# Will this change to a Trainium2 kernel pass its check?

The kernel runs 3 model parts in a row (retnet, t5enc, opt) on the 8 cores of one Trainium2 chip. It is written with Tile and Bass and kept as a source tree under src/, which a build step joins into one file. The check builds it, runs it in the instruction-level simulator with the race detector on, and compares the outputs with a reference. The source before the change passes.

## The change

~~~diff
--- a/src/opt/steps.py
+++ b/src/opt/steps.py
@@ -45,11 +45,14 @@
     L.net = Net(L.plan, L.block)
     make_plan(L)
     L.plan.trace(L.tc)
+def finish(L):
+    L.exchange.finish()
+    seen_by_sync(L.tc, L.exchange.counted, L.stream.counted)
 STEPS = {
     "tiles": lambda L: L.allocate(), "consts": state.constants, "late_consts": state.late_constants,
     "vectors": loads.load_vectors, "columns": state.turn_vectors,
     **{f"w_{key}": lambda L, key=key: L.w[key, 0].load_now() for key in "qkvo"},
-    "open": open_block, "close": lambda L: L.exchange.close(), "finish": lambda L: L.exchange.finish(),
+    "open": open_block, "close": lambda L: L.exchange.close(), "finish": finish,
     "table": lambda L: L.nc.scalar.preload_act_table_set("natural_log_exp_and_others"),
     "n": norm.normalize, "t": norm.turn_first, "plan": run_plan,
 }
--- a/src/schedule.py
+++ b/src/schedule.py
@@ -7,9 +7,9 @@
 from src.t5enc import plan as t5enc_plan
 from src.t5enc import steps as t5enc
 RETNET_TO_T5ENC = (
-    ("retnet", "hold"), ("t5enc", "load_attention"), ("retnet", "D1 D2 D3 D4 E5 close"),
-    ("t5enc", "gains x0 x1 x2 r0 k0,0 q0,0 k1,0 q1,0 x3"), ("retnet", "S0 S1 S2 S3"), ("t5enc", "x4 x5"),
-    ("retnet", "S4 S5"), ("t5enc", "load_out load_ffn r1 k0,1 open_first"),
+    ("retnet", "hold"), ("t5enc", "load_attention"), ("retnet", "D1 D2 D3 D4"), ("t5enc", "gains x0"),
+    ("retnet", "E5 close"), ("t5enc", "x1 x2 kp0,0 r0 ke0,0 q0,0 k1,0 q1,0 x3"), ("retnet", "S0 S1 S2 S3"),
+    ("t5enc", "x4 x5"), ("retnet", "S4 S5"), ("t5enc", "load_out load_ffn kp0,1 r1 ke0,1 open_first"),
 )
 keep_apart(
     retnet_plan.PLACES, "hr wdn wdn3 x1 x1_early hidT",
--- a/src/t5enc/plan.py
+++ b/src/t5enc/plan.py
@@ -33,5 +33,5 @@
         ("lo", 32, 2), ("ssown", 4 * HALF), ("ssall0", 4 * HALF), ("nmax", 32, 4), ("rsum", 32, 4)),
     within=(0, CONSTANTS),
 )
-SETS = {"acc": (7, 6), "turned": (4, 5), "down": (5, 6)}
+SETS = {"acc": (7, 6), "turned": (4, 5), "R": (3, 2), "down": (5, 6)}
 
--- a/src/t5enc/qkv.py
+++ b/src/t5enc/qkv.py
@@ -1,13 +1,20 @@
 from src.common.hw import ALU, KT, OWN, P
 from src.common.pe import Sum, times_rows
 from src.t5enc.config import HALF, TH
-def project_kq(L, which, pair, h):
+def _sum_kq(L, which, pair, h):
     weights = {"k": L.wk, "q": L.wq}[which]
-    evacuate = {"k": _evacuate_k, "q": _evacuate_q}[which]
     cols = slice(h * HALF, (h + 1) * HALF)
     mine = slice(pair * P, (pair + 1) * P)
-    total = Sum(L, which, [P, HALF], KT, lambda kt: (weights[:, kt, mine], L.xT[:, kt, cols]), "acc")
-    return total.chunks(4, 0.79, lambda ps: evacuate(L, ps, pair, h))
+    return Sum(L, which, [P, HALF], KT, lambda kt: (weights[:, kt, mine], L.xT[:, kt, cols]), "acc")
+def _evacuate(L, which, ps, pair, h):
+    {"k": _evacuate_k, "q": _evacuate_q}[which](L, ps, pair, h)
+def project_kq(L, which, pair, h):
+    return _sum_kq(L, which, pair, h).chunks(4, 0.79, lambda ps: _evacuate(L, which, ps, pair, h))
+def multiply_k(L, pair, h):
+    L.early[pair, h] = _sum_kq(L, "k", pair, h)
+    L.early[pair, h].run()
+def finish_k(L, pair, h):
+    _evacuate(L, "k", L.early[pair, h].ps, pair, h)
 def _evacuate_k(L, ps, pair, h):
     cols = slice(h * HALF, (h + 1) * HALF)
     L.nc.vector.tensor_tensor(out=L.kT[:, pair, cols], in0=ps[:], in1=L.R[:, cols], op=ALU.mult)
--- a/src/t5enc/start.py
+++ b/src/t5enc/start.py
@@ -33,7 +33,7 @@
     ms = L.tile("ms", [P, TH], F32, slot=1)
     mean_square(nc, ms[:], L.ss[:, cols], EPS, 1.0)
     rsqrt_pow(nc, L.rstd[:, cols], ms[:], L.minus_half)
-    spread(L, split_rstd(L, L.rstd[:, cols], h), L.R[:, h * HALF : (h + 1) * HALF], "acc")
+    spread(L, split_rstd(L, L.rstd[:, cols], h), L.R[:, h * HALF : (h + 1) * HALF], "R")
 def split_rstd(L, rstd, slot=0):
     hi, lo = (L.tile(name, [P, TH], slot=slot) for name in ("hi", "lo"))
     split(L.nc, hi[:], lo[:], rstd)
--- a/src/t5enc/steps.py
+++ b/src/t5enc/steps.py
@@ -25,7 +25,7 @@
     def __init__(self, program):
         super().__init__(program, "t5enc", 1, PLACES, SETS)
         self.fill = Fillers()
-        self.PT, self.y1, self.sq, self.gu = {}, {}, {}, {}
+        self.early, self.PT, self.y1, self.sq, self.gu = {}, {}, {}, {}, {}
     def inlet(self):
         self.x = self.tile("x", [P, CORES, TT, OWN])
         self.xs = self.tile("xs", [P, TT, OWN])
@@ -61,6 +61,7 @@
     "gains": start.turn_gains, "x": start.take, "r": start.statistics,
     "k": lambda L, pair, h: now(L, qkv.project_kq(L, "k", pair, h)),
     "q": lambda L, pair, h: now(L, qkv.project_kq(L, "q", pair, h)),
+    "kp": qkv.multiply_k, "ke": qkv.finish_k,
     "addk": lambda L, pair, h: L.fill.add(qkv.project_kq(L, "k", pair, h)),
     "addq": lambda L, pair, h: L.fill.add(qkv.project_kq(L, "q", pair, h)),
     "addv": lambda L, tt: L.fill.add(qkv.project_v(L, tt)),
~~~

## Review

The change reorders steps within the RetNet-to-T5 transition, gives the R spread its own PSUM set, splits the k projection, and adds a seen_by_sync call in finish. Which names does src/opt/steps.py import, and what do its finish and open_block lines do?

~~~text
$ cat -n src/opt/steps.py | sed -n '1,75p'
1	from src.common.hw import CORES, P
2	from src.common.order import seen_by_sync
3	from src.opt import loads, norm, state
4	from src.opt.attention import attention
5	from src.opt.config import CHUNKS, LAYERS, READERS, WINDOWS
6	from src.opt.mlp import down, up
7	from src.opt.net import Net
8	from src.opt.outproj import out_proj
9	from src.opt.qkv import qkv
10	from src.opt.sums import combine
11	def store(L, c, n, arrived):
12	    dst = L.output.out[c * P : (c + 1) * P, :].rearrange("t (b q i f) -> t i q b f", b=2, q=CORES // 2, i=2)[:, n]
13	    src = L.h[c][:].rearrange("p s (q b) i f -> p (s q) b i f", b=2)[:, :, :, n]
14	    emit = lambda: [L.output.copy(dst[:, :, b], src[:, :, b], engine) for b, engine in enumerate(("sync", "scalar"))]
15	    L.plan.add(f"store.1.{c}.{n}", "SP", 0.6, [arrived], emit, lat=2.0)
16	def see_what_is_over(L, op):
17	    emit = lambda: seen_by_sync(L.tc, L.exchange.counted, L.stream.counted)
18	    L.plan.add("seen", "SP", 3.0, [op], emit)
19	def make_plan(L):
20	    w, prev = L.w, [None] * CHUNKS
21	    h_ready = [[]] * CHUNKS
22	    for layer in range(LAYERS):
23	        if layer:
24	            start, end = WINDOWS["qkvo", 1]
25	            for n, key in enumerate("qkvo"):
26	                window = [start + (end - start) * k / 4 for k in (n, n + 1)]
27	                w[key, layer].plan(window, L.users["prompt"])
28	        done = [qkv(L, layer, c, h_ready[c]) for c in range(CHUNKS)]
29	        w["up", layer].plan(WINDOWS["up", layer], L.users["qkvo", 0] if layer else ())
30	        mixed = [attention(L, layer, c, done) for c in range(CHUNKS)]
31	        post = [out_proj(L, layer, c, mixed[c], prev[c]) for c in range(CHUNKS)]
32	        hids = [up(L, layer, c, post[c][0]) for c in range(CHUNKS)]
33	        w["down", layer].plan(WINDOWS["down", layer], L.users["up", 0] if layer else ())
34	        if layer:
35	            see_what_is_over(L, hids[-1][0][-1])
36	        partials = [down(L, layer, c, hids[c], post[c][1]) for c in range(CHUNKS)]
37	        sums = [combine(L, layer, c, *partials[c]) for c in range(CHUNKS)]
38	        h_ready, prev = [gathered for gathered, _ in sums], [biased for _, biased in sums]
39	    for c in range(CHUNKS):
40	        for n, arrived in enumerate(sums[c][0]):
41	            store(L, c, n, arrived)
42	def open_block(L):
43	    L.block = L.exchange.open(L.received(), sems=READERS + 45, stream="opt", readers=READERS)
44	def run_plan(L):
45	    L.net = Net(L.plan, L.block)
46	    make_plan(L)
47	    L.plan.trace(L.tc)
48	STEPS = {
49	    "tiles": lambda L: L.allocate(), "consts": state.constants, "late_consts": state.late_constants,
50	    "vectors": loads.load_vectors, "columns": state.turn_vectors,
51	    **{f"w_{key}": lambda L, key=key: L.w[key, 0].load_now() for key in "qkvo"},
52	    "open": open_block, "close": lambda L: L.exchange.close(), "finish": lambda L: L.exchange.finish(),
53	    "table": lambda L: L.nc.scalar.preload_act_table_set("natural_log_exp_and_others"),
54	    "n": norm.normalize, "t": norm.turn_first, "plan": run_plan,
55	}
~~~

Imports cover seen_by_sync, and a "seen" task already calls it inside the plan at lines 16-18. How does src/schedule.py order the whole run, and which keep_apart rules guard RetNet against t5enc and what follows opt's finish?

~~~text
$ cat -n src/schedule.py | sed -n '1,80p'
1	from src.common.arena import banks_apart, keep_apart
2	from src.common.steps import run
3	from src.opt import plan as opt_plan
4	from src.opt import steps as opt
5	from src.retnet import plan as retnet_plan
6	from src.retnet import steps as retnet
7	from src.t5enc import plan as t5enc_plan
8	from src.t5enc import steps as t5enc
9	RETNET_TO_T5ENC = (
10	    ("retnet", "hold"), ("t5enc", "load_attention"), ("retnet", "D1 D2 D3 D4 E5 close"),
11	    ("t5enc", "gains x0 x1 x2 r0 k0,0 q0,0 k1,0 q1,0 x3"), ("retnet", "S0 S1 S2 S3"), ("t5enc", "x4 x5"),
12	    ("retnet", "S4 S5"), ("t5enc", "load_out load_ffn r1 k0,1 open_first"),
13	)
14	keep_apart(
15	    retnet_plan.PLACES, "hr wdn wdn3 x1 x1_early hidT",
16	    t5enc_plan.PLACES, "x xs xT wk wq wv Z kT qT v junk ones flip gv gv2 gT gT2 ms rstd hi lo")
17	banks_apart(retnet_plan.SETS, "out", t5enc_plan.SETS, "turned acc")
18	T5ENC_TO_OPT = (
19	    ("opt", "tiles vectors"), ("t5enc", t5enc.LAST), ("opt", "w_q w_k table columns0 columns1"),
20	    ("t5enc", "D0 D1 D2 hold_rows"), ("opt", "w_v w_o consts n0"), ("t5enc", "close"), ("opt", "open"),
21	    ("t5enc", "D3"), ("opt", "t0 n1"), ("t5enc", "D4"), ("opt", "t1 n2"), ("t5enc", "D5,0,2 D5,1,2"),
22	    ("opt", "t2 late_consts"),
23	)
24	keep_apart(
25	    t5enc_plan.PLACES, "hidall1 hidall1_last wd x1res yown late_rows more_rows last_rows", opt_plan.PLACES,
26	    "rows xn_full w0 h m mix hid stats res1 bias mask eps bn mv rstd first_gb first_gb32 vrow vcol own_gb own_gb32")
27	banks_apart(t5enc_plan.SETS, "down", opt_plan.SETS, "acc t")
28	ORDER = (
29	    ("retnet", "begin"), ("retnet", retnet.ATTENTION), ("retnet", retnet.FFN),
30	    ("t5enc", "tiles load_gains"), ("retnet", retnet.LAST),
31	    *RETNET_TO_T5ENC,
32	    ("t5enc", t5enc.ATTENTION), ("t5enc", t5enc.FFN),
33	    *T5ENC_TO_OPT,
34	    ("opt", "plan finish close"),
35	)
36	def trace(layers):
37	    steps = {"retnet": retnet.STEPS, "t5enc": t5enc.STEPS, "opt": opt.STEPS}
38	    for name, order in ORDER:
39	        run(layers[name], order, steps[name])
~~~

What does seen_by_sync emit, and on which counters?

~~~text
$ cat -n src/common/order.py | sed -n '1,80p'
1	from concourse import mybir
2	SYNC = mybir.DependencyInfo(mybir.DependencyClass.Sync, mybir.DependencyReason.DATA)
3	def instruction(one):
4	    return one if isinstance(one, mybir.Instruction) else one.ins
5	def after(tc, later, earlier, reason):
6	    tc.add_manual_dep(instruction(later), instruction(earlier).name, SYNC, reason=reason)
7	def after_all(tc, later, earlier, reason):
8	    for one in earlier:
9	        after(tc, later, one, reason)
10	def engine_waits(tc, engine, sem, count, name):
11	    with tc.tile_critical(name=name, done={}):
12	        engine.wait_ge(sem, count)
13	def seen_by_sync(tc, *marks):
14	    here = tc.nc.sync.nop()
15	    for mark in marks:
16	        after_all(tc, here, mark.values(), "ahead of the kernel's end")
17	    return here
~~~

The banks_apart call on line 17 of src/schedule.py names turned and acc but not R, and seen_by_sync issues one sync nop with a dependency on each mark. Which SETS, banks_apart and PSUM placement lines exist over the whole of src/?

~~~text
$ grep -rnE 'SETS|banks_apart|psum|PSUM|bank' src
src/retnet/start.py:57:    v, g = ([L.bank(n, [P, DV]) for _ in FIRST] for n in "vg")
src/retnet/start.py:58:    qk = [L.bank("qk", [P, 4, P]) for _ in range(2)]
src/retnet/project.py:10:            L.qk_ps[b] = L.bank("qk", [P, 4, P])
src/retnet/plan.py:40:SETS = {"any": tuple(range(8)), "out": (0, 1, 2, 3)}
src/retnet/steps.py:7:from src.retnet.plan import PLACES, SETS
src/retnet/steps.py:20:        super().__init__(program, "retnet", 0, PLACES, SETS)
src/retnet/attention.py:12:    L.st_ps[b] = [L.bank("scores", [P, 4, P]) for _ in range(0, b + 1, 4)]
src/retnet/start_pe.py:64:        L, bank = self.L, self.qk[0]
src/retnet/start_pe.py:73:            one = self.nc.tensor.matmul(bank[:, 0, k : k + 1], row, col, start=True, stop=True)
src/retnet/start_pe.py:74:        move = lambda room: self.nc.vector.tensor_copy(out=L.cols[:], in_=bank[:, 0, 0 : 2 * NJ + 1])
src/schedule.py:1:from src.common.arena import banks_apart, keep_apart
src/schedule.py:17:banks_apart(retnet_plan.SETS, "out", t5enc_plan.SETS, "turned acc")
src/schedule.py:27:banks_apart(t5enc_plan.SETS, "down", opt_plan.SETS, "acc t")
src/common/arena.py:35:def banks_apart(held, held_sets, early, early_sets):
src/common/arena.py:36:    taken = {bank for name in held_sets.split() for bank in held[name]}
src/common/arena.py:38:        assert not taken & {*early[name]}, f"{name} shares banks with {held_sets}"
src/common/arena.py:42:        self.psum = stack.enter_context(tc.tile_pool(name="banks", bufs=1, space=bass.MemoryType.PSUM))
src/common/arena.py:65:    def bank(self, name, shape, dtype=F32, at="any"):
src/common/arena.py:67:            banks, turn = self.sets[at], self.turns[at]
src/common/arena.py:69:            at = banks[turn % len(banks)]
src/common/arena.py:70:        banks = -(-prod(shape[1:]) * mybir.dt.size(dtype) // BANK_BYTES)
src/common/arena.py:71:        assert 0 <= at <= BANKS - banks, f"{name} reaches behind the last bank"
src/common/arena.py:73:        return self.arena.psum.tile(shape, dtype, name=label, tag=label, offset=at * BANK_BYTES)
src/common/pe.py:8:    ps = layer.bank(name, shape, F32, at)
src/common/pe.py:13:        self.layer, self.bank = layer, lambda: layer.bank(name, shape, F32, at)
src/common/pe.py:18:            self.ps = self.bank()
src/common/pe.py:42:    ps = layer.bank("turned", [P, len(pieces), P], BF, at)
src/common/pe.py:50:    ps = layer.bank(name, [P, n, 2] if len(pieces) > 1 else [P, 1, n], BF, at)
src/common/program.py:23:        self.tile, self.tiles, self.bank = self.window.tile, self.window.tiles, self.window.bank
src/opt/state.py:10:from src.opt.plan import PLACES, ROTATING, SETS
src/opt/state.py:14:        super().__init__(program, "opt", 2, PLACES, SETS)
src/opt/plan.py:25:SETS = {"acc": (0, 1, 2, 3, 4), "s": (5, 6), "t": (7,)}
src/opt/plan.py:26:ROTATING = {"sm": 3, "p": 4, "pt": 2, "yp": 2, "acc": len(SETS["acc"]), "s": 1, "t": 1}
src/opt/attention.py:14:            L.live["s", c, j] = ps = [L.bank("s", [P, n], at="s") for _ in range(2)]
src/opt/attention.py:34:            L.live["pt", c, j] = ps = L.bank("pt", [P, 2, nk, P], BF, "t")
src/opt/attention.py:44:            L.live["mix", c, j] = ps = L.bank("mix", [P, P], at="acc")
src/t5enc/start.py:41:def spread(L, pair, out, bank):
src/t5enc/start.py:43:    ps = L.bank("R", [P, TH, P], F32, bank)
src/t5enc/plan.py:36:SETS = {"acc": (7, 6), "turned": (4, 5), "down": (5, 6)}
src/t5enc/steps.py:8:from src.t5enc.plan import PLACES, SETS
(54 lines in all)
~~~

The order of steps in src/schedule.py shows opt finish before opt close. Where are finish, close and counted defined or called over the whole of src/?

~~~text
$ grep -rnE 'finish|counted|def close|\.close\(|seen_by_sync' src
src/retnet/steps.py:31:    L.exchange.close()
src/retnet/steps.py:43:def close(L):
src/retnet/steps.py:44:    L.exchange.close()
src/retnet/ffn.py:35:    finish(L, b, total.ps, cols)
src/retnet/ffn.py:43:        finish(L, b, one.ps, cols)
src/retnet/ffn.py:44:def finish(L, b, ps, cols):
src/schedule.py:34:    ("opt", "plan finish close"),
src/common/stream.py:40:        self.held, self.counted = [], {}
src/common/stream.py:54:        self.counted |= dict.fromkeys((sem.num for sem in batch.counts), marker)
src/common/order.py:13:def seen_by_sync(tc, *marks):
src/common/exchange.py:14:    def __init__(self, tc, cc, sems, readers, counted):
src/common/exchange.py:15:        self.tc, self.cc, self.counted = tc, cc, counted
src/common/exchange.py:21:        self.counted[sem.sem.num] = wait = self.cc.wait_inc(sem, n, **how)
src/common/exchange.py:86:        self.counted, self.blocks = {}, []
src/common/exchange.py:94:        self.block = Block(self.tc, cc, list(cc.sems[asked - sems :]), readers, self.counted)
src/common/exchange.py:97:    def close(self):
src/common/exchange.py:100:    def finish(self):
src/common/pe.py:27:    def chunks(self, count, cost, finish):
src/common/pe.py:31:                finish(self.ps)
src/opt/steps.py:2:from src.common.order import seen_by_sync
src/opt/steps.py:17:    emit = lambda: seen_by_sync(L.tc, L.exchange.counted, L.stream.counted)
src/opt/steps.py:52:    "open": open_block, "close": lambda L: L.exchange.close(), "finish": lambda L: L.exchange.finish(),
src/t5enc/steps.py:57:    "close": lambda L: L.exchange.close(),
src/t5enc/steps.py:70:    "mix": attention.mix, "o": outproj.project_mix, "X": outproj.finish_x1, "ss": outproj.square_sums,
src/t5enc/outproj.py:17:def finish_x1(L, half, m):
~~~

RetNet holds any over 8 banks and out over banks 0 to 3, so R at (3, 2) overlaps out; banks rotate per set in src/common/arena.py. Does the arena code wait when a bank is taken by an overlapping tile from another set or layer?

~~~text
$ cat -n src/common/arena.py | sed -n '1,80p'
1	from math import prod
2	from typing import NamedTuple
3	import concourse.bass as bass
4	from concourse import mybir
5	from src.common.hw import BF, F32
6	SBUF_BYTES = 212832
7	BANKS, BANK_BYTES = 8, 2048
8	GRAIN = 32
9	class Place(NamedTuple):
10	    at: int
11	    size: int
12	    slots: int
13	def lay(at, *rows):
14	    places = {}
15	    for name, size, *slots in rows:
16	        size = -(-size // GRAIN) * GRAIN
17	        places[name] = Place(at, size, slots[0] if slots else 1)
18	        at += size * places[name].slots
19	    return places
20	def plan(*floors, within=(0, SBUF_BYTES)):
21	    table = {}
22	    for floor in floors:
23	        clash = table.keys() & floor.keys()
24	        assert not clash, f"placed twice: {sorted(clash)}"
25	        table |= floor
26	    for name, p in table.items():
27	        assert within[0] <= p.at and p.at + p.size * p.slots <= within[1], f"{name} is outside of {within}"
28	    return table
29	def keep_apart(held, held_names, early, early_names):
30	    for old in held_names.split():
31	        for new in early_names.split():
32	            a, b = held[old], early[new]
33	            apart = a.at + a.size * a.slots <= b.at or b.at + b.size * b.slots <= a.at
34	            assert apart, f"{new} is filled while {old} is held"
35	def banks_apart(held, held_sets, early, early_sets):
36	    taken = {bank for name in held_sets.split() for bank in held[name]}
37	    for name in early_sets.split():
38	        assert not taken & {*early[name]}, f"{name} shares banks with {held_sets}"
39	class Arena:
40	    def __init__(self, tc, stack):
41	        self.sbuf = stack.enter_context(tc.tile_pool(name="arena", bufs=1))
42	        self.psum = stack.enter_context(tc.tile_pool(name="banks", bufs=1, space=bass.MemoryType.PSUM))
43	        self.serial = 0
44	    def label(self, name):
45	        self.serial += 1
46	        return f"{name}_{self.serial}"
47	    def window(self, places, sets=None):
48	        return Window(self, places, sets or {})
49	class Window:
50	    def __init__(self, arena, places, sets):
51	        self.arena, self.places, self.sets = arena, places, sets
52	        self.turns = dict.fromkeys([*places, *sets], 0)
53	    def tile(self, name, shape, dtype=BF, slot=None, skip=0):
54	        place = self.places[name]
55	        size = prod(shape[1:]) * mybir.dt.size(dtype) + skip
56	        assert size <= place.size, f"{name}: {size} bytes do not fit in {place.size}"
57	        if slot is None:
58	            slot = self.turns[name] % place.slots
59	            self.turns[name] += 1
60	        assert 0 <= slot < place.slots, f"{name} has no slot {slot}"
61	        label = self.arena.label(name)
62	        return self.arena.sbuf.tile(shape, dtype, name=label, tag=label, offset=place.at + slot * place.size + skip)
63	    def tiles(self, name, shape, dtype=BF):
64	        return [self.tile(name, shape, dtype, slot=i) for i in range(self.places[name].slots)]
65	    def bank(self, name, shape, dtype=F32, at="any"):
66	        if isinstance(at, str):
67	            banks, turn = self.sets[at], self.turns[at]
68	            self.turns[at] += 1
69	            at = banks[turn % len(banks)]
70	        banks = -(-prod(shape[1:]) * mybir.dt.size(dtype) // BANK_BYTES)
71	        assert 0 <= at <= BANKS - banks, f"{name} reaches behind the last bank"
72	        label = self.arena.label(f"ps_{name}")
73	        return self.arena.psum.tile(shape, dtype, name=label, tag=label, offset=at * BANK_BYTES)
~~~

The grep placed the R bank at line 43 of src/t5enc/start.py. Which reads and writes do take, statistics, turn_gains and spread make?

~~~text
$ cat -n src/t5enc/start.py | sed -n '1,75p'
1	from src.common.consts import flipped_identity
2	from src.common.hw import D, F32, KT, OWN, P
3	from src.common.norms import mean_square, rsqrt_pow, split, square_sum
4	from src.common.pe import times_gains, turned, vector_columns
5	from src.t5enc.config import EPS, HALF, PAIRS, T, TH, TT
6	def start_tiles(L):
7	    nc = L.nc
8	    L.ones = L.tile("ones", [P, P])
9	    nc.vector.memset(L.ones[:], 1.0)
10	    L.flip = L.tile("flip", [P, P])
11	    flipped_identity(nc, L.flip, L.ones)
12	    L.xT = L.tile("xT", [P, KT, T])
13	    L.ss = L.tile("ms", [P, TT], F32, slot=0)
14	    L.R = L.tile("R", [P, T], F32)
15	    L.kT = L.tile("kT", [P, PAIRS, T])
16	    L.qT = L.tile("qT", [P, PAIRS, TT, P])
17	    L.v = L.tile("v", [P, TT, OWN])
18	    L.rstd = L.tile("rstd", [P, TT], F32)
19	def turn_gains(L):
20	    L.gT = vector_columns(L, "gT", L.gv, "acc")
21	    L.gT2 = vector_columns(L, "gT2", L.gv2, "acc")
22	def take(L, tt):
23	    nc, n = L.nc, KT // 2
24	    for part in range(2):
25	        pieces = [L.x[:, kt // 2, tt, kt % 2 * P : (kt % 2 + 1) * P] for kt in range(part * n, (part + 1) * n)]
26	        ps = turned(L, pieces, "turned")
27	        kts = slice(part * n, (part + 1) * n)
28	        times_gains(nc, L.xT[:, kts, tt * P : (tt + 1) * P], ps[:], L.gT[:, kts])
29	    junk = L.tile("junk", [P, D // OWN, OWN])
30	    square_sum(nc, junk[:], L.x[:, :, tt, :], L.ss[:, tt : tt + 1], D**-0.5)
31	def statistics(L, h):
32	    nc, cols = L.nc, slice(h * TH, (h + 1) * TH)
33	    ms = L.tile("ms", [P, TH], F32, slot=1)
34	    mean_square(nc, ms[:], L.ss[:, cols], EPS, 1.0)
35	    rsqrt_pow(nc, L.rstd[:, cols], ms[:], L.minus_half)
36	    spread(L, split_rstd(L, L.rstd[:, cols], h), L.R[:, h * HALF : (h + 1) * HALF], "acc")
37	def split_rstd(L, rstd, slot=0):
38	    hi, lo = (L.tile(name, [P, TH], slot=slot) for name in ("hi", "lo"))
39	    split(L.nc, hi[:], lo[:], rstd)
40	    return hi, lo
41	def spread(L, pair, out, bank):
42	    nc = L.nc
43	    ps = L.bank("R", [P, TH, P], F32, bank)
44	    for i in range(TH):
45	        for n, part in enumerate(pair):
46	            column = part[:, i : i + 1].broadcast_to([P, P])
47	            nc.tensor.matmul(ps[:, i, :], column, L.ident[:], start=n == 0, stop=n == 1)
48	    nc.scalar.copy(out, ps[:].rearrange("p a b -> p (a b)"))
~~~

The arena places every bank tile at a fixed offset under a fresh label, and spread runs before S0 to S5 in r0. Which RetNet tiles hold out banks, and which steps read them?

~~~text
$ cat -n src/retnet/ffn.py | sed -n '1,80p'
1	from src.common.exchange import rows, slots
2	from src.common.hw import ACT, ALU, AXIS, BF, CORES, F32, OWN, P
3	from src.common.norms import mean_square, rsqrt_pow
4	from src.common.pe import Sum, product, times_rows
5	from src.retnet.attention import turn_rows
6	from src.retnet.config import DV, EPS_RMS, NB, NE, NJ
7	def second_rms(L, b):
8	    nc = L.nc
9	    ss, mse = (L.tile(n, [P, 1], F32) for n in ("ss2", "mse2"))
10	    sums = L.x1r[b][:, :, NJ * P :].bitcast(F32).rearrange("p c o -> p (c o)")
11	    nc.vector.reduce_sum(out=ss[:], in_=sums, axis=AXIS.X)
12	    mean_square(nc, mse[:], ss[:], EPS_RMS)
13	    L.rs2[b] = L.tile("rs2", [P, 1], F32)
14	    rsqrt_pow(nc, L.rs2[b][:], mse[:], L.minus_half)
15	def up_proj(L, b):
16	    x1 = lambda c, j: L.x1r[b][:, c, j * P : (j + 1) * P].bitcast(BF)
17	    L.u_ps[b] = product(L, "u", [P, DV], [(x1(c, j), L.wup[:, c, j, :]) for c in range(CORES) for j in range(NJ)])
18	def gelu(L, b):
19	    L.hid[b] = L.tile("hid", [P, DV])
20	    times_rows(L.nc, L.hid[b][:], L.u_ps[b][:], L.rs2[b][:], ACT.Gelu_apprx_tanh)
21	def turn_hid(L, b):
22	    L.hidT[b] = turn_rows(L, L.hid[b], "hidT", slot=b)
23	def share_hid(L, b):
24	    n = NE // 2
25	    for js in (slice(0, n), slice(n, NE)) if b == NB - 1 else (slice(0, NE),):
26	        L.hidden_rows = L.ffn_block.gather((slots(L.hr[b][:, :, js]), rows(L.hidT[b][:, js])))
27	def _down(L, b, cols):
28	    tiles = [(c, j) for js in (range(NE // 2), range(NE // 2, NE)) for c in range(CORES) for j in js]
29	    pair = lambda c, j: (L.hr[b][:, c, j, :], L.wdn[c][:, j, cols])
30	    return Sum(L, "d", [P, cols.stop - cols.start], len(tiles), lambda i: pair(*tiles[i]), "out")
31	def down_proj(L, b):
32	    cols = slice(0, OWN)
33	    total = _down(L, b, cols)
34	    total.run()
35	    finish(L, b, total.ps, cols)
36	def last_down_proj(L, b):
37	    halves = [slice(0, OWN // 2), slice(OWN // 2, OWN)]
38	    sums = [_down(L, b, cols) for cols in halves]
39	    for one in sums:
40	        one.run(one.n // 2)
41	    for one, cols in zip(sums, halves):
42	        one.run()
43	        finish(L, b, one.ps, cols)
44	def finish(L, b, ps, cols):
45	    L.nc.vector.tensor_tensor(out=L.next.own(b)[:, cols], in0=ps[:], in1=L.x1[b][:, cols], op=ALU.add)
46	    L.next.give(L.rows_block, b, cols.start, cols.stop)
47	def store(L, b):
48	    L.output.store(b, L.next.landing(b))
~~~

RetNet evacuates its out banks in D and E5, lines 31 to 45 of src/retnet/ffn.py, and S only stores landings; r0 still follows E5, so the out banks have no later RetNet reader. The new nop depends on the counted marks of the exchange and of the stream; line 21 of src/common/exchange.py takes those of the exchange from wait_inc. Where do the libraries define wait_inc, block_collective and the collective guard?

~~~text
$ grep -rnE 'block_collective|def wait_inc|def collective|shared_outs' lib/concourse
(library or docs, not printed)
~~~

The grep pointed to lib/concourse/tile.py lines 607 to 806. What do wait_inc and block_collective promise at lines 700 to 779?

~~~text
$ cat -n lib/concourse/tile.py | sed -n '700,779p'
(library or docs, not printed)
~~~

Line 21 of src/common/exchange.py records each wait_inc as a mark in counted. Which code in src/ calls the counted verbs, and which of them stand inside a SwitchCoreId arm?

~~~text
$ grep -rnE 'to_rank0|SwitchCoreId|_count\(|\.has_read|\.forward\(|\.scatter\(|\.arrive\(|\.settle|wait_inc' src
src/common/exchange.py:20:    def _count(self, sem, n, **how):
src/common/exchange.py:21:        self.counted[sem.sem.num] = wait = self.cc.wait_inc(sem, n, **how)
src/common/exchange.py:29:            self._count(sem, self.reading[sem], block_collective=True)
src/common/exchange.py:34:            self._count(sem, count, block_collective=True)
src/common/exchange.py:42:        return self._count(sem, count, acquire=[dst for dst, _ in pairs])
src/common/exchange.py:44:        return self._count(sem, sum(mask.bit_count() for mask in masks), acquire=tiles)
src/common/exchange.py:47:            read = self._reader(sum(mask.bit_count() for *_, mask in transfers(0)))
src/common/exchange.py:48:        for arm in self.tc.SwitchCoreId([ENG.Pool], n=128):
src/common/exchange.py:59:        self._count(sem, sum(mask.bit_count() for mask in masks), acquire_for_writing=sources)
src/common/exchange.py:62:        return self.arrive(sem, [ANY], [dst])
src/common/exchange.py:65:        return self.arrive(sem, SHARE.values(), [buf[:, 0]])
src/common/exchange.py:69:        return self.arrive(sem, [ANY], [buf[:, 1]])
src/common/exchange.py:73:        self.has_read(read, SWAP.values(), [src[:, :, part]])
src/common/exchange.py:74:        return self.arrive(sem, SWAP.values(), [buf[:, :, part]])
src/common/exchange.py:75:    def to_rank0(self, buf, src):
src/common/exchange.py:77:        for arm in self.tc.SwitchCoreId([ENG.Pool], n=128):
src/common/exchange.py:82:                self.arrive(sem, [engines_to(x) for x in others], [buf[:, x] for x in others])
src/common/exchange.py:102:            block.settle()
src/opt/sums.py:26:        arrived.append(L.net.scatter(f"{key}2a.{layer}.{c}.{n}", L.m[c], src, evacs[part], release, part))
src/opt/net.py:28:        return [first, self._op("fwd." + name, lambda: self.block.forward(buf, near), [first], self.FORWARD)]
src/opt/net.py:34:        return self._op(name, lambda: self.block.scatter(buf, get_src(), part, sem, read), deps, self.SCATTER, release)
src/opt/net.py:36:        return self._op(name, lambda: self.block.to_rank0(buf, buf[:, 0]), deps, self.COLLECT)
src/t5enc/down.py:36:        L.rows_block.to_rank0(landing, own[:])
~~~

to_rank0 is called in src/opt/net.py line 36 and src/t5enc/down.py line 36, so marks in arms can reach counted. Line 26 of src/opt/sums.py calls scatter. In which order do scatter, to_rank0 and the final readers come?

~~~text
$ cat -n src/opt/sums.py | sed -n '1,60p'
1	from concourse import bass
2	from src.common.hw import ALU, CORES, D, P
3	from src.common.norms import square_sum
4	from src.opt.config import LAYERS
5	from src.opt.norm import own_norm
6	def spread(L, key, layer, c, sums, opened, closed, res, biased):
7	    nc, add = L.nc, L.plan.add
8	    pair = L.ids.of("vector", "pair", lambda rank: rank // 2)
9	    evacs, own = [], []
10	    for i in range(2):
11	        def evacuate(i=i):
12	            if i == 0:
13	                L.live["y", c] = L.tile("yp", [P, CORES // 2, 2, P])
14	            nc.scalar.copy(L.live["y", c][:, :, i, :], sums[i].ps[:])
15	        def keep(i=i):
16	            mine = sums[i].ps[:, bass.ds(pair, 1), :].rearrange("p q f -> p (q f)")
17	            half = res[:, i * P : (i + 1) * P]
18	            nc.vector.tensor_tensor(half, mine, half, op=ALU.add)
19	        acquire = () if i else ("yp",)
20	        evacs.append(add(f"{key}e.{layer}.{c}.{i}", "ACT", 0.57, [closed[i], *evacs], evacuate, acquire=acquire))
21	        own.append(add(f"{key}k.{layer}.{c}.{i}", "DVE", 0.3, [evacs[-1], biased], keep, release=[(opened[i], "acc")]))
22	    src = lambda: L.live["y", c]
23	    arrived = []
24	    for n, part in enumerate(parts(key, layer)):
25	        release = [(evacs[0], "yp")] if part.stop == 2 else []
26	        arrived.append(L.net.scatter(f"{key}2a.{layer}.{c}.{n}", L.m[c], src, evacs[part], release, part))
27	    return arrived, own
28	def parts(key, layer):
29	    return [slice(0, 1), slice(1, 2)] if (key, layer) == ("d", LAYERS - 1) else [slice(0, 2)]
30	def total(L, key, layer, c, n, part, arrived, own, res, out, accum=None):
31	    nc, add = L.nc, L.plan.add
32	    cols = slice(part.start * P, part.stop * P)
33	    get = lambda x: L.m[c][:, x, part].rearrange("p i f -> p (i f)")
34	    size = part.stop - part.start
35	    def first():
36	        for x in range(2):
37	            nc.vector.tensor_tensor(res[:, cols], res[:, cols], get(x), op=ALU.add)
38	    def last():
39	        if accum is None:
40	            nc.vector.tensor_tensor(out[:, cols], res[:, cols], get(2), op=ALU.add)
41	        else:
42	            nc.vector.scalar_tensor_tensor(out, res[:], 1.0, get(2), ALU.mult, ALU.add, accum_out=accum)
43	    a = add(f"{key}R.{layer}.{c}.{n}", "DVE", 0.25 + 0.3 * size, [arrived, *own[part]], first)
44	    return add(f"{key}x.{layer}.{c}.{n}", "DVE", 0.16 + 0.13 * size, [a], last)
45	def squares(L, layer, c, x, ready):
46	    emit = lambda: square_sum(L.nc, L.xn[c][:], x[:], L.stat[c][:, 1:2], float(D) ** 0.5)
47	    return L.plan.add(f"sq.{layer}.{c}", "ACT", 0.5, [ready], emit)
48	def combine(L, layer, c, arrived, own):
49	    nc, add = L.nc, L.plan.add
50	    if layer == LAYERS - 1:
51	        by_rank = L.h[c][:].rearrange("p s q i f -> p (s q) i f")
52	        out = by_rank[:, 0].rearrange("p i f -> p (i f)")
53	        sums = []
54	        for n, part in enumerate(parts("d", layer)):
55	            e = total(L, "d", layer, c, n, part, arrived[n], own, L.res[0][c], out)
56	            sums.append(L.net.collect(f"out.{layer}.{c}.{n}", by_rank[:, :, n], [e]))
57	        return sums, None
58	    e = total(L, "d", layer, c, 0, slice(0, 2), arrived[0], own, L.res[0][c], L.res[1][c][:], L.stat[c][:, 0:1])
59	    apply, gathered = own_norm(L, 0, layer + 1, c, L.res[1][c], [e, squares(L, layer, c, L.res[1][c], e)])
60	    emit = lambda: nc.vector.tensor_tensor(L.res[1][c][:], L.res[1][c][:], L.bias[:, 2 * layer + 2, :], op=ALU.add)
~~~

src/opt/sums.py line 56 adds a last-layer collect whose mark comes from an arm. Banks and acc turns were worked through. What result does the check give on the changed kernel?

## Verdict

1. The change moves gains and x0 ahead of E5, splits two k projections around the statistics, gives spread set R, and adds a sync nop after opt's finish.
2. Banks: schedule.py line 17 leaves R out of its check, and R shares banks 2 and 3 with RetNet's out. ffn.py lines 36 to 45 evacuate out in E5, traced before r0. The tile R also advances turn R (arena.py line 59), so r0 takes bank 2 and r1 bank 3; harmless.
3. acc: gains use 7 and 6, kp0,0 7, q0,0 6, k1,0 7, q1,0 6, kp0,1 7. Spread no longer takes acc, so no acc turn falls between kp and ke. The next turn is bank 6, as before.
4. SBUF: keep_apart in schedule.py lines 14 to 16 covers xT, junk, gT and gT2 against hr, wdn, wdn3, x1, x1_early and hidT.
5. kp0,0 follows x0 to x2, and kp0,1 follows x3 to x5; ke follows r.
6. The risk that weighs most is the nop: its marks include last-layer collects from inside arms (exchange.py line 82, sums.py line 56). tile.py lines 756 to 760 say that, where arms announce different totals on a slot, the join brings the lower ones up to the highest, and the nop is traced in finish, after the plan and before close. Whether the dependency is accepted remains open, weighed as likely sound.

Forecast: passes.

## The check

~~~text
tile_stack_retnet_t5enc_opt.py: 50 modules, 2338 lines
Relative error of output 0 in the simulator: 4.518e-03
Relative error of output 1 in the simulator: 6.231e-03
Relative error of output 2 in the simulator: 7.882e-03
1 passed
~~~

## What the pass rests on

The check passed, which closes the manual dependency question by result only. The early k sum rests on set R lying apart from its acc bank. What do the docs state about tiles placed with offset= that overlap a tile still to be used?

~~~text
$ grep -rnE 'offset=|overlap.*(release|tile)|released.*(later|use|read)' docs/trainium-docs/programming-models/02-tile.md
(library or docs, not printed)
~~~

A tile's first write waits until earlier tiles on its bytes had their last use, by line 48 of docs/trainium-docs/programming-models/02-tile.md. Does the text say what happens when that last use is traced after the new tile's write?

~~~text
$ cat -n docs/trainium-docs/programming-models/02-tile.md | sed -n '46,68p'
(library or docs, not printed)
~~~

Line 48 makes a first write wait for the last use of earlier tiles on its bytes, and line 62 names a compile deadlock for a single instruction whose source tile and a different destination tile share bytes. Set R now gives r0 bank 2 by its second entry. Does the build fail if that entry is bank 7?

The bank choice for set R guards the k sum that kp0,0 leaves in PSUM bank 7 until ke0,0. The tile R already advanced the turn counter, so r0 takes the second entry of the set. With 7 there, the first matmul of spread must wait for the last use of the k sum, which is the vector multiply in ke0,0. That multiply reads L.R, which the scalar copy behind spread writes. The waits form a cycle, so the scheduler should report a deadlock at the build.

~~~diff
--- a/src/t5enc/plan.py
+++ b/src/t5enc/plan.py
@@ -33,5 +33,5 @@
         ("lo", 32, 2), ("ssown", 4 * HALF), ("ssall0", 4 * HALF), ("nmax", 32, 4), ("rsum", 32, 4)),
     within=(0, CONSTANTS),
 )
-SETS = {"acc": (7, 6), "turned": (4, 5), "R": (3, 2), "down": (5, 6)}
+SETS = {"acc": (7, 6), "turned": (4, 5), "R": (3, 7), "down": (5, 6)}
 
~~~

deadlock at the build: the scheduler reports the R bank tile of r0 waiting for the release of the k bank tile, whose last reader in ke0,0 waits for L.R.

~~~text
tile_stack_retnet_t5enc_opt.py: 50 modules, 2338 lines
E   concourse.bass_interp.DeadlockException: Deadlock detected!
E   Tile ps_R_318_2342 (needed by I-2343, InstMatmult from src/t5enc/start.py:47) is waiting for a slot of tag 'ps_R_318' (without tag= or offset=, a tile's tag is its name) of pool 'banks' (bufs=1); live tiles on the bytes of that tag's free slots: ps_k_314_2318.
E   If tiles on the same bytes must be live at the same time, give one of them other bytes, for example with offset= or a larger ring window.
Core 0 deadlocked waiting for tile slot ps_R_318_2342 (space=PSUM, bytes=262144, tag=Some("ps_R_318_banks_98")) in I-2343
(cores stuck: [0]; every core's waits and its program are in check.log)
1 failed
~~~

## Why

In src/t5enc/qkv.py, multiply_k leaves the k sum in an acc bank, 7 for kp0,0, until finish_k multiplies it by L.R. Between them, spread in src/t5enc/start.py fills a PSUM tile of set R and copies it to L.R. The changed plan gives that set banks 3 and 2, apart from acc, and passed. With the set at (3, 7), the build ended in "Deadlock detected!": ps_R_318, at the matmul on line 47 of start.py, waited for the bytes of ps_k_314, whose multiply needs what spread produces. The runs do not isolate the other parts, among them x0 ahead of E5 and the sync nop in finish.

In these runs, the kernel passed when the bank that spread filled held no k sum still waiting for L.R, and the build deadlocked when it did.

Read before the verdict: src/opt/steps.py:1-75, src/schedule.py:1-80, src/common/order.py:1-80, src/common/arena.py:1-80, src/t5enc/start.py:1-75, src/retnet/ffn.py:1-80, lib/concourse/tile.py:700-779, src/opt/sums.py:1-60.
